# Will this change to a Trainium2 kernel pass its check?

The kernel runs 3 model parts in a row (pythia1b, helium, granmoe) on the 8 cores of one Trainium2 chip. It is written with Tile and Bass and kept as a source tree under src/, which a build step joins into one file. The check builds it, runs it in the instruction-level simulator with the race detector on, and compares the outputs with a reference. The source before the change passes.

## The change

~~~diff
--- a/src/common/fold.py
+++ b/src/common/fold.py
@@ -1,14 +1,9 @@
 from src.common import matmul
 from src.common.names import ALU
-from src.common.order import wait
 def parts(k, bank, out, parts_, *marks):
     return matmul.group(k, bank, out, [(k.use(k.ident)[:], part) for part in parts_], *marks)
-def parts_on_dve(k, s, acc, parts_):
+def parts_on_dve(k, acc, recv):
     nc = k.nc
-    m = k.dve.up(nc.vector.tensor_tensor(out=acc[:], in0=parts_[0], in1=parts_[1], op=ALU.add))
-    for part in parts_[2:]:
-        m = k.dve.up(nc.vector.tensor_tensor(out=acc[:], in0=acc[:], in1=part, op=ALU.add), after=m)
-    s.frees(m, acc)
-    wait(nc.vector, m)
-    return m
+    first = k.dve.up(nc.vector.tensor_tensor(out=acc[:], in0=recv[:, 0:4, :], in1=recv[:, 4:8, :], op=ALU.add))
+    return first, k.dve.up(nc.vector.tensor_tensor(out=acc[:, 0:2, :], in0=acc[:, 0:2, :], in1=acc[:, 2:4, :], op=ALU.add), after=first)
 
--- a/src/helium/fold.py
+++ b/src/helium/fold.py
@@ -1,8 +1,17 @@
 from src.common import evacuate, fold
+from src.common.names import ALU
 from src.helium.config import ROWS
 def arrived(k, s):
     p = k.he
     s.frees(k.pool.up(k.nc.gpsimd.tensor_copy(out=p.seen[:], in_=p.recv[1][0:1, 0, 0:16])), p.seen, p.recv[1])
+def tile_on_dve(k, s, j):
+    p = k.he
+    acc = k.py.acc[0]
+    done, m = fold.parts_on_dve(k, acc, p.recv[j])
+    there = k.dve.up(k.nc.vector.tensor_tensor(out=p.own[j][:], in0=acc[:, 0, :], in1=acc[:, 1, :], op=ALU.add), after=m)
+    s.frees(done, p.recv[j])
+    s.frees(there, p.own[j], acc)
+    return there
 def tile(k, s, j):
     p = k.he
     bank = k.banks.next(s)
--- a/src/pythia1b/fold.py
+++ b/src/pythia1b/fold.py
@@ -3,11 +3,13 @@
 from src.pythia1b.config import HALF, columns
 def tile_on_dve(k, s, half, j):
     nc, p = k.nc, k.py
-    recv, out = p.recv[half][j], p.own[half][j]
-    done = fold.parts_on_dve(k, s, p.acc, [recv[:, r, :] for r in range(8)])
-    there = k.dve.up(nc.vector.scalar_tensor_tensor(out=out[:], in0=p.acc[:], scalar=p.bias[:, j:j + 1], in1=p.xct[:, j, columns(half)], op0=ALU.add, op1=ALU.add))
+    recv, out, acc = p.recv[half][j], p.own[half][j], p.acc[half]
+    done, m = fold.parts_on_dve(k, acc, recv)
+    m = k.dve.up(nc.vector.tensor_tensor(out=acc[:, 0, :], in0=acc[:, 0, :], in1=acc[:, 1, :], op=ALU.add), after=m)
+    there = k.dve.up(nc.vector.scalar_tensor_tensor(out=out[:], in0=acc[:, 0, :], scalar=p.bias[:, j:j + 1], in1=p.xct[:, j, columns(half)], op0=ALU.add, op1=ALU.add), after=m)
     s.frees(done, recv)
-    s.frees(there, out, p.acc, p.bias, p.xct)
+    s.frees(there, out, acc, p.bias, p.xct)
+    return there
 def tile(k, s, half, j):
     p = k.py
     bank = k.banks.next(s)
--- a/src/pythia1b/mix.py
+++ b/src/pythia1b/mix.py
@@ -25,7 +25,7 @@
         bank = k.banks.next(s)
         pairs = [(p.v[0:n, j, m * P:(m + 1) * P], p.pt[half][0:n, j, :]) for j, n in key_tiles(half)]
         done = matmul.group(k, bank, bank.f[:, 0:HALF], pairs, k.mark["pt", half], k.mark["values"])
-        there = evacuate.copy(k, nc.vector, bank, done, p.mix[half][:, m, :], bank.f[:, 0:HALF])
+        there = evacuate.copy(k, nc.scalar, bank, done, p.mix[half][:, m, :], bank.f[:, 0:HALF])
     k.mark["mix", half] = there
     s.frees(there, p.mix[half])
     s.frees(done, p.v, p.pt[half])
--- a/src/pythia1b/norm.py
+++ b/src/pythia1b/norm.py
@@ -7,6 +7,14 @@
     for c in range(4):
         m = k.dve.up(nc.vector.bn_stats(out=p.stats[:, i, c, :], in_=p.x[i][:, 512 * c:512 * c + 512]))
     return k.dve.up(nc.vector.bn_aggr(out=p.var[:, i, :], in_=p.stats[:, i]), after=m)
+def statistics_on_act(k, s):
+    nc, p = k.nc, k.py
+    act = nc.scalar
+    m = k.act.up(act.activation(out=p.junk[:], in_=p.x[2][:], func=ACT.Copy, accum_out=p.sums[:, 0:1]))
+    m = k.act.up(act.activation(out=p.mv[:, 1, 2:3], in_=p.sums[:, 0:1], func=ACT.Copy, scale=-1.0 / 2048), after=m)
+    m = k.act.up(act.activation(out=p.junk[:], in_=p.x[2][:], func=ACT.Square, bias=p.mv[:, 1, 2:3], scale=1.0, accum_out=p.sums[:, 1:2]), after=m)
+    s.frees(m, p.junk, p.sums)
+    return m
 def turn(k, s, i, h, reader):
     nc, p = k.nc, k.py
     bank = k.banks.next(s)
@@ -33,11 +41,14 @@
         if i < 2:
             warm.fill(k, s, (6, 16)[i])
     return vectors, more
-def root(k, s, m):
+def root(k, s, first, last):
     nc, p = k.nc, k.py
-    wait(nc.scalar, m)
-    rooted = k.act.up(nc.scalar.activation(out=p.mv[:, 0, :], in_=p.var[:, :, 1], func=ACT.Sqrt, bias=setup.eps_column(k, EPS), scale=1.0))
-    k.dve.up(nc.vector.tensor_scalar_mul(p.mv[:, 1, :], p.var[:, :, 0], -1.0), after=m)
+    eps = setup.eps_column(k, EPS)
+    wait(nc.scalar, first)
+    k.act.up(nc.scalar.activation(out=p.mv[:, 0, 0:2], in_=p.var[:, :, 1], func=ACT.Sqrt, bias=eps, scale=1.0))
+    rooted = k.act.up(nc.scalar.activation(out=p.mv[:, 0, 2:3], in_=p.sums[:, 1:2], func=ACT.Sqrt, bias=eps, scale=1.0 / 2048), after=last)
+    nc.scalar.preload_act_table(ACT.Exp)
+    k.dve.up(nc.vector.tensor_scalar_mul(p.mv[:, 1, 0:2], p.var[:, :, 0], -1.0), after=first)
     m = k.dve.up(nc.vector.reciprocal(out=p.mv[:, 0, :], in_=p.mv[:, 0, :]), after=rooted)
     m = k.dve.up(nc.vector.tensor_copy(out=p.split[:, :, 0, :], in_=p.mv[:]), after=m)
     m = k.dve.up(nc.vector.tensor_tensor(out=p.split[:, :, 1, :], in0=p.mv[:], in1=p.split[:, :, 0, :], op=ALU.subtract), after=m)
@@ -46,7 +57,7 @@
 def spread(k, s, m):
     nc, p = k.nc, k.py
     marks = []
-    for v, out, engine in ((1, p.mean, nc.vector), (0, p.root, nc.scalar)):
+    for v, out, engine in ((1, p.mean, nc.scalar), (0, p.root, nc.scalar)):
         bank = k.banks.next(s)
         wait(nc.tensor, bank.free, m)
         for i in range(3):
--- a/src/pythia1b/plan.py
+++ b/src/pythia1b/plan.py
@@ -13,9 +13,11 @@
         self.w_o = a("mlp", 0, "w_o", [P, 2, 2048], BF, (0, 10))
         self.w_up = [a("mlp", 8192 * (1 + i), f"w_up{i}", [P, 4, 1024], BF, (0, 6)) for i in range(4)]
         self.w_down = [a("mlp", 8192 * (5 + i), f"w_down{i}", [P, 2, 2048], BF, (0, 10)) for i in range(4)]
-        self.stats = a("att", 14208, "stats", [P, 3, 4, 6], F32, (1, 2))
+        self.stats = a("att", 14208, "stats", [P, 2, 4, 6], F32, (1, 2))
+        self.sums = a("att", 14400, "sums", [P, 2], F32, (1, 2))
+        self.junk = a("att", 5376, "junk", [P, 2048], BF, (1, 1))
         self.mv = a("att", 14496, "mv", [P, 2, 3], F32, (1, 2))
-        self.var = a("att", 14528, "var", [P, 3, 2], F32, (1, 2))
+        self.var = a("att", 14528, "var", [P, 2, 2], F32, (1, 2))
         self.split = a("att", 14560, "split", [P, 2, 2, 3], BF, (1, 2))
         self.mean = a("part", 6144, "mean_bc", [P, ROWS], F32, (2, 7))
         self.root = a("part", 7680, "root_bc", [P, ROWS], F32, (2, 7))
@@ -46,7 +48,7 @@
         self.y = [a("late", 6144 + 3072 * j, f"y{j}", [P, 8, HALF], BF, (0, 10)) for j in range(2)]
         self.own = [[a("small", 6144 + 768 * (1 - h) + 384 * j, f"own{h}{j}", [P, HALF], BF, (5, 11)) for j in range(2)] for h in range(2)]
         self.seen = a("const", 1824, "seen", [1, 16], BF, (0, 1))
-        self.acc = a("small", 9472, "acc", [P, HALF], F32, (6, 6))
+        self.acc = [a("early", 24576, "acc0", [P, 4, HALF], F32, (10, 10)), a("early", 56320, "acc1", [P, 4, HALF], F32, (6, 6))]
         self.rows = [[a("mlp", 16384 + 4096 * j, f"rows0{j}", [Q, 2, 8, P], BF, (10, 11)) for j in range(2)], a("small", 8448, "rows1", [Q, 2, 1, 256], BF, (6, 11))]
         self.late_rows = k.nc.dram_tensor("late_rows", [Q, 2, 8, 256], BF)
 
--- a/src/pythia1b/project.py
+++ b/src/pythia1b/project.py
@@ -52,13 +52,11 @@
     ready = [gain(k, p.ha, "pythia1b_g_a", c, nc.scalar if c in ON_ACT else nc.vector) for c in range(K)]
     wait(nc.tensor, more)
     keys = products(k, s, "w_k", (0, 1), ready)
-    norm.statistics(k, 1)
-    stats = norm.statistics(k, 2)
-    for c in range(0, K, 2):
-        hm_act = gain(k, p.hm, "pythia1b_g_m", c, nc.scalar)
-    split = norm.root(k, s, stats)
-    for c in range(1, K, 2):
-        hm_dve = gain(k, p.hm, "pythia1b_g_m", c, nc.vector)
+    stats = norm.statistics(k, 1), norm.statistics_on_act(k, s)
+    for c in range(K):
+        hm = gain(k, p.hm, "pythia1b_g_m", c, nc.vector)
+        if c == 7:
+            split = norm.root(k, s, *stats)
     vectors = k.vectors[1].turn(s)
     (q0,) = products(k, s, "w_q", (0,))
     spread = norm.spread(k, s, split)
@@ -76,11 +74,11 @@
     (v1,) = products(k, s, "w_v", (1,))
     turned_q = rotary.turn(k, s, p.q, q_0, swapped, angles)
     values = [finish(k, s, 4 + j, *v, p.vt[:, j, :], k.col("pythia1b_b_v", j), 1.0, spread) for j, v in enumerate((v0, v1))]
-    s.frees(hm_act, p.xt, p.hm)
-    s.frees(hm_dve, p.xt, p.hm)
+    s.frees(hm, p.xt, p.hm)
     s.frees(ready[15], p.xt)
     s.frees(ready[14], p.xt)
-    s.frees(stats, *p.x, p.stats)
+    s.frees(stats[0], *p.x, p.stats)
+    s.frees(stats[1], p.x[2])
     s.frees(v1[1], p.ha, p.w_v)
     s.frees(keys[1][1], p.w_k)
     s.frees(q1[1], p.w_q)
--- a/src/pythia1b/rotary.py
+++ b/src/pythia1b/rotary.py
@@ -8,10 +8,11 @@
 def turn(k, s, t, there, swap, angles):
     nc, p = k.nc, k.py
     bank, swapped = swap
-    wait(nc.vector, there, angles, k.mark.get("turned"))
-    a = k.dve.up(nc.vector.tensor_tensor(out=p.turn[:, 0, :], in0=t[0:TURNED, 0, :], in1=p.cos[:], op=ALU.mult))
-    wait(nc.vector, swapped)
+    wait(nc.gpsimd, there, angles, k.mark.get("turned"))
+    own = k.pool.up(nc.gpsimd.tensor_tensor(out=p.turn[:, 0, :], in0=t[0:TURNED, 0, :], in1=p.cos[:], op=ALU.mult))
+    wait(nc.vector, swapped, angles, k.mark.get("turned"))
     bank.free = k.dve.up(nc.vector.tensor_tensor(out=p.turn[:, 1, :], in0=bank.f[0:TURNED, 0:ROWS], in1=p.sin[:], op=ALU.mult))
-    k.mark["turned"] = k.dve.up(nc.vector.tensor_tensor(out=t[0:TURNED, 0, :], in0=p.turn[:, 0, :], in1=p.turn[:, 1, :], op=ALU.add), after=bank.free)
+    wait(nc.gpsimd, own, bank.free)
+    k.mark["turned"] = k.pool.up(nc.gpsimd.tensor_tensor(out=t[0:TURNED, 0, :], in0=p.turn[:, 0, :], in1=p.turn[:, 1, :], op=ALU.add))
     return k.mark["turned"]
 
--- a/src/pythia1b/scores.py
+++ b/src/pythia1b/scores.py
@@ -1,5 +1,4 @@
 from src.common import softmax
-from src.common.names import ACT
 from src.common.order import wait
 from src.pythia1b.config import HEAD_TILES, Q
 def tile(k, s, i):
@@ -19,7 +18,6 @@
     k.mark["p", i] = there = softmax.divide(k, *powers_)
     s.frees(there, k.py.p[i], k.py.soft)
 def emit(k, s):
-    k.nc.scalar.preload_act_table(ACT.Exp)
     made = {i: tile(k, s, i) for i in (2, 3, 0, 1)}
     k.mark["scores"] = made[1][1]
     s.frees(made[1][1], k.mask)
--- a/src/pythia1b/tables.py
+++ b/src/pythia1b/tables.py
@@ -8,7 +8,7 @@
     done = transpose.into(k, bank, pairs, Q)
     for h, t in enumerate((p.cos, p.sin)):
         src = bank.b[64 * h:64 * h + 64, 0:ROWS].rearrange("e (r q) -> e q r", r=4)
-        there = evacuate.copy(k, nc.vector, bank, done, t[:].rearrange("e (q r) -> e q r", r=4), src)
+        there = evacuate.copy(k, nc.scalar, bank, done, t[:].rearrange("e (q r) -> e q r", r=4), src)
         s.frees(there, t)
     s.frees(done, p.angles)
     return there
--- a/src/schedule.py
+++ b/src/schedule.py
@@ -81,23 +81,22 @@
         up.tiles(k, s, EARLY, (0,))
         wait(k.nc.vector, k.mark["hid", EARLY, 0])
         fold.tile_on_dve(k, s, LATE, 0)
-        up.tiles(k, s, EARLY, (1, 2, 3, 4))
+        up.tiles(k, s, EARLY, (1, 2))
     k.x.gather_tiles(p.y[0][:], p.own[LATE][0][:])
     with Section(k) as s:
         fold.tile(k, s, LATE, 1)
     k.x.gather_tiles(p.y[1][:], p.own[LATE][1][:])
     with Section(k) as s:
-        up.tiles(k, s, EARLY, (5, 6))
-        wait(k.nc.sync, k.mark["hid", EARLY, 6])
+        up.tiles(k, s, EARLY, (3, 4))
+        wait(k.nc.sync, k.mark["hid", EARLY, 4])
         k.stream.run(s, helium_load.gate_up(k, 1))
-        up.tiles(k, s, EARLY, (7,))
+        up.tiles(k, s, EARLY, (5, 6, 7))
         rows.turn(k, s, p.own[LATE], (0, 1), p.rows[LATE], p.rows[LATE][:, :, 0])
     rows.send(k, p.late_rows, p.rows[LATE])
 def helium(k):
     with Section(k) as s:
         k.nc.scalar.preload_act_table(ACT.Sqrt)
         gains = helium_norm.gains(k, s)
-        down.tiles(k, s, EARLY, EVEN[:5], k.nc.scalar)
         total = helium_norm.squares(k, s)
         first = [gate.first_products(k, s, gains), *(gate.products(k, s, f) for f in (1, 2))]
         root = helium_norm.root(k, s, total)
@@ -112,7 +111,6 @@
         k.stream.run(s, granmoe_load.cache(k, "k"))
         k.stream.run(s, granmoe_load.projections(k))
     with Section(k) as s:
-        down.tiles(k, s, EARLY, EVEN[5:6])
         helium_down.tiles(k, s, range(8))
     k.x.scatter_parts(k.he.recv[0][:], k.he.part[0][:])
     with Section(k) as s:
@@ -128,40 +126,39 @@
     k.x.scatter_parts(he.recv[1][:], he.part[1][:])
     with Section(k) as s:
         k.nc.scalar.preload_act_table(ACT.Sqrt)
-        down.tiles(k, s, EARLY, EVEN[6:])
-    k.x.scatter_parts(p.recv[EARLY][0][:], p.part[EARLY][0][:])
-    with Section(k) as s:
-        down.tiles(k, s, EARLY, ODD[:2])
+        down.tiles(k, s, EARLY, EVEN[:5])
         h, squared = granmoe_norm.rows(k, s)
         wait(k.nc.sync, h)
         root = granmoe_norm.root(k, s, squared)
         there = granmoe_project.emit(k, s, h, root)
-        down.tiles(k, s, EARLY, ODD[2:4])
+        down.tiles(k, s, EARLY, EVEN[5:])
+    k.x.scatter_parts(p.recv[EARLY][0][:], p.part[EARLY][0][:])
     out = k.outs[0]
     rows.store(k, [ENG.SP], [(k.nc.sync, p.rows[LATE][:, :, 0], out[192:384, 0:256]),
                             (k.nc.sync, p.late_rows[:, :, 1:8].rearrange("p t r f -> p t (r f)"), out[192:384, 256:])])
     with Section(k) as s:
         new, _ = granmoe_project.turn(k, s, there)
         k.stream.run(s, granmoe_load.cache(k, "v")[2:])
-        folded = helium_fold.tile(k, s, 1)
-        down.tiles(k, s, EARLY, ODD[4:5])
+        down.tiles(k, s, EARLY, ODD[:2])
+        folded = helium_fold.tile_on_dve(k, s, 1)
+        down.tiles(k, s, EARLY, ODD[2:4])
         rows.turn(k, s, he.own, (0, 1), he.rows, he.rows[:, :, :, 0], folded)
         helium_fold.arrived(k, s)
     rows.send_tiles(k, he.rows)
     with Section(k) as s:
-        down.tiles(k, s, EARLY, ODD[5:])
+        down.tiles(k, s, EARLY, ODD[4:])
     k.x.scatter_parts(p.recv[EARLY][1][:], p.part[EARLY][1][:])
     with Section(k) as s:
         turned = keys.pairs(k, s, range(12))
         there = granmoe_scores.emit(k, s, turned)
-        folded = fold.tile(k, s, EARLY, 0)
+        folded = fold.tile_on_dve(k, s, EARLY, 0)
         there = granmoe_mix.turn(k, s, there)
         rows.turn(k, s, p.own[EARLY], (0,), p.rows[EARLY][0], p.rows[EARLY][0][:, :, 0], folded)
     rows.send(k, p.rows[EARLY][0], p.rows[EARLY][0])
     with Section(k) as s:
         there = granmoe_mix.values(k, s, there, new)
+        output.project(k, s, there)
         folded = fold.tile(k, s, EARLY, 1)
-        output.project(k, s, there)
     output.send(k)
     with Section(k) as s:
         rows.turn(k, s, p.own[EARLY], (1,), p.rows[EARLY][1], p.rows[EARLY][1][:, :, 0], folded)
~~~

## Review

The diff moves memory in src/pythia1b/plan.py: it adds sums, junk and two acc tiles, and shrinks stats and var. The question for this file is which tiles are placed at the same arena offsets as junk, sums, acc0 and acc1, and what the last pair of numbers of each tile says about its lifetime.

~~~text
$ cat -n src/pythia1b/plan.py | sed -n '1,60p'
1	from src.common.names import BF, F32, P
2	from src.pythia1b.config import FF_TILES, HALF, K, Q, ROWS
3	class Plan:
4	    def __init__(self, k):
5	        a = k.arena.place
6	        self.w_k = a("early", 0, "w_k", [P, K, 256], BF, (0, 2))
7	        self.w_q = a("early", 8192, "w_q", [P, K, 256], BF, (0, 2))
8	        self.w_v = a("early", 16384, "w_v", [P, K, 256], BF, (0, 2))
9	        self.x = [a("early", 24576 + 4096 * i, f"x{i}", [P, 2048], BF, (0, 1)) for i in range(3)]
10	        self.xt = a("early", 36864, "xt", [P, K, ROWS], BF, (1, 2))
11	        self.ha = a("early", 49152, "ha", [P, K, ROWS + 2], BF, (1, 2))
12	        self.hm = a("hm", 0, "hm", [P, K, ROWS + 2], BF, (1, 6))
13	        self.w_o = a("mlp", 0, "w_o", [P, 2, 2048], BF, (0, 10))
14	        self.w_up = [a("mlp", 8192 * (1 + i), f"w_up{i}", [P, 4, 1024], BF, (0, 6)) for i in range(4)]
15	        self.w_down = [a("mlp", 8192 * (5 + i), f"w_down{i}", [P, 2, 2048], BF, (0, 10)) for i in range(4)]
16	        self.stats = a("att", 14208, "stats", [P, 3, 4, 6], F32, (1, 2))
17	        self.mv = a("att", 14496, "mv", [P, 2, 3], F32, (1, 2))
18	        self.var = a("att", 14528, "var", [P, 3, 2], F32, (1, 2))
19	        self.split = a("att", 14560, "split", [P, 2, 2, 3], BF, (1, 2))
20	        self.mean = a("part", 6144, "mean_bc", [P, ROWS], F32, (2, 7))
21	        self.root = a("part", 7680, "root_bc", [P, ROWS], F32, (2, 7))
22	        self.tmp = [a("part", 9216 + 1536 * i, f"tmp{i}", [P, ROWS], F32, (2, 2)) for i in range(2)]
23	        self.pre = [a("part", 9216 + 768 * i, f"pre{i}", [P, HALF], F32, (3, 6)) for i in range(4)]
24	        self.folded = a("const", 1632, "folded", [P, 14, 2], F32, (2, 6))
25	        self.up_bias = a("const", 1760, "up_bias", [P, FF_TILES, 2], F32, (2, 6))
26	        self.soft = a("const", 1536, "soft", [Q, 4, 4], F32, (3, 4))
27	        self.bias = a("const", 1600, "bias_od", [P, 2], F32, (0, 11))
28	        self.xc = a("att", 2304, "xc", [P, 3, 256], BF, (1, 6))
29	        self.angle_rows = a("att", 1536, "angle_rows", [Q, 2, P], BF, (0, 1))
30	        self.angles = a("part", 2048, "angles", [Q, 4, 4, 32], BF, (0, 2))
31	        self.xct = a("att", 0, "xct", [P, 2, ROWS], BF, (0, 11))
32	        self.cos = a("att", 3840, "cos", [64, ROWS], BF, (0, 2))
33	        self.sin = a("att", 4608, "sin", [64, ROWS], BF, (0, 2))
34	        self.k = a("att", 5376, "k", [P, 2, ROWS], BF, (2, 4))
35	        self.q = a("att", 6912, "q", [P, 2, ROWS], BF, (2, 4))
36	        self.v = a("att", 8448, "v", [P, 3, 256], BF, (2, 4))
37	        self.vt = a("part", 0, "vt", [P, 2, ROWS], BF, (2, 4))
38	        self.turn = a("att", 9984, "turn", [64, 2, ROWS], F32, (2, 2))
39	        self.p = [a("att", 9984 + 768 * i, f"p{i}", [Q, ROWS], BF, (3, 4)) for i in range(4)]
40	        self.pt = [a("att", 3840, "pt_early", [P, 2, HALF], BF, (4, 4)), a("att", 13056, "pt_late", [P, 3, HALF], BF, (4, 4))]
41	        self.mix = [a("att", 1536, "mix_early", [P, 2, HALF], BF, (4, 10)), a("att", 4608, "mix_late", [P, 2, HALF], BF, (4, 5))]
42	        self.hid = [[a("hid", 3072 * (1 - h) + 384 * f, f"hid{h}{f}", [P, HALF], BF, (4, 5) if h else (6, 10)) for f in range(FF_TILES)] for h in range(2)]
43	        self.part = [[a("part", 3072 * j, f"part{h}{j}", [P, 8, HALF], BF, (5, 6) if h else (7, 11)) for j in range(2)] for h in range(2)]
44	        self.recv = [None, [a("late", 3072 * j, f"recv1{j}", [P, 8, HALF], BF, (0, 6)) for j in range(2)]]
45	        self.recv[0] = [a(*at, f"recv0{j}", [P, 8, HALF], BF, life) for j, (at, life) in enumerate(((("att", 2304), (7, 11)), (("mlp", 24576), (10, 11))))]
46	        self.y = [a("late", 6144 + 3072 * j, f"y{j}", [P, 8, HALF], BF, (0, 10)) for j in range(2)]
47	        self.own = [[a("small", 6144 + 768 * (1 - h) + 384 * j, f"own{h}{j}", [P, HALF], BF, (5, 11)) for j in range(2)] for h in range(2)]
48	        self.seen = a("const", 1824, "seen", [1, 16], BF, (0, 1))
49	        self.acc = a("small", 9472, "acc", [P, HALF], F32, (6, 6))
50	        self.rows = [[a("mlp", 16384 + 4096 * j, f"rows0{j}", [Q, 2, 8, P], BF, (10, 11)) for j in range(2)], a("small", 8448, "rows1", [Q, 2, 1, 256], BF, (6, 11))]
51	        self.late_rows = k.nc.dram_tensor("late_rows", [Q, 2, 8, 256], BF)
~~~

The listing is the plan before the change. Against it, the diff places junk at att 5376 with life (1, 1), on bytes of k, q and v with life (2, 4); sums at 14400 lies right behind the shrunk stats; acc0 and acc1 lie in early with lives 10 and 6. The question for src/pythia1b/project.py, which the diff edits, is in what order statistics, gains, root, spread and the writes of k, q and v are emitted, and which marks each of them takes.

~~~text
$ cat -n src/pythia1b/project.py | sed -n '1,80p'
1	from src.common import evacuate, matmul, transpose
2	from src.common.names import ACT, ALU, P
3	from src.common.order import wait
4	from src.pythia1b import norm, rotary, tables
5	from src.pythia1b.config import K, ROWS, SCALE
6	ALL = slice(0, ROWS)
7	ON_ACT = (6, 9, 12, 15)
8	N = ROWS + 2
9	def gain(k, out, name, c, engine):
10	    nc, p = k.nc, k.py
11	    wait(engine, *(k.mark["xt", i, c // 8] for i in range(3)))
12	    if engine is nc.scalar:
13	        return k.act.up(engine.activation(out=out[:, c, ALL], in_=p.xt[:, c, :], func=ACT.Copy, scale=k.col(name, c)))
14	    return k.dve.up(nc.vector.tensor_scalar_mul(out[:, c, ALL], p.xt[:, c, :], k.col(name, c)))
15	def products(k, s, name, tiles, marks=None):
16	    nc, p = k.nc, k.py
17	    w = {"w_k": p.w_k, "w_q": p.w_q, "w_v": p.w_v}[name]
18	    banks = [k.banks.next(s) for _ in tiles]
19	    wait(nc.tensor, *(bank.free for bank in banks))
20	    for c in range(K):
21	        wait(nc.tensor, marks and marks[c], k.mark[name, c // 4])
22	        for bank, m in zip(banks, tiles):
23	            inst = nc.tensor.matmul(bank.f[:, 0:N], lhsT=w[:, c, m * P:(m + 1) * P], rhs=p.ha[:, c, :], start=c == 0, stop=c == K - 1)
24	    done = k.pe.up(inst)
25	    return [(bank, done) for bank in banks]
26	def finish(k, s, slot, bank, done, out, bias, scale, spread):
27	    nc, p = k.nc, k.py
28	    tmp, column = p.tmp[slot % 2], p.folded[:, slot, 1:2]
29	    wait(nc.vector, done, k.mark.get(("tmp", slot % 2)))
30	    summed = k.dve.up(nc.vector.tensor_scalar(out=column, in0=bank.f[:, ROWS + 1:ROWS + 2], scalar1=bias, scalar2=scale, op0=ALU.add, op1=ALU.mult))
31	    m = norm.centre(k, bank, done, ROWS, ALL, tmp, bank.f[:, ROWS:ROWS + 1], *spread)
32	    wait(nc.scalar, m)
33	    there = k.act.up(nc.scalar.activation(out=out, in_=tmp[:], func=ACT.Identity, bias=column, scale=scale))
34	    k.mark["tmp", slot % 2] = there
35	    s.frees(summed, p.folded)
36	    s.frees(m, p.mean, p.root)
37	    s.frees(there, tmp, p.folded)
38	    return there
39	def turn_values(k, s):
40	    nc, p = k.nc, k.py
41	    bank = k.banks.next(s)
42	    pairs = [(bank.b[:, P * (2 * i + j):P * (2 * i + j + 1)], p.vt[:, j, P * i:P * (i + 1)]) for i in range(3) for j in range(2)]
43	    done = transpose.into(k, bank, pairs, P)
44	    there = evacuate.copy(k, nc.vector, bank, done, p.v[:].rearrange("p i e -> p (i e)"), bank.b[:, 0:6 * P])
45	    s.frees(done, p.vt)
46	    s.frees(there, p.v)
47	    k.mark["values"] = there
48	def emit(k, s, vectors, more):
49	    nc, p = k.nc, k.py
50	    for engine in (nc.vector, nc.scalar):
51	        wait(engine, vectors)
52	    ready = [gain(k, p.ha, "pythia1b_g_a", c, nc.scalar if c in ON_ACT else nc.vector) for c in range(K)]
53	    wait(nc.tensor, more)
54	    keys = products(k, s, "w_k", (0, 1), ready)
55	    norm.statistics(k, 1)
56	    stats = norm.statistics(k, 2)
57	    for c in range(0, K, 2):
58	        hm_act = gain(k, p.hm, "pythia1b_g_m", c, nc.scalar)
59	    split = norm.root(k, s, stats)
60	    for c in range(1, K, 2):
61	        hm_dve = gain(k, p.hm, "pythia1b_g_m", c, nc.vector)
62	    vectors = k.vectors[1].turn(s)
63	    (q0,) = products(k, s, "w_q", (0,))
64	    spread = norm.spread(k, s, split)
65	    (q1,) = products(k, s, "w_q", (1,))
66	    wait(nc.vector, vectors)
67	    tables.up_bias(k, s, vectors)
68	    k0, k1 = (finish(k, s, j, *keys[j], p.k[:, j, :], k.col("pythia1b_b_k", j), 1.0, spread) for j in range(2))
69	    angles = tables.angles(k, s)
70	    q_0 = finish(k, s, 2, *q0, p.q[:, 0, :], k.col("pythia1b_b_q", 0), SCALE, spread)
71	    swapped = rotary.swap(k, s, p.k, k0)
72	    (v0,) = products(k, s, "w_v", (0,))
73	    turned_k = rotary.turn(k, s, p.k, k0, swapped, angles)
74	    q_1 = finish(k, s, 3, *q1, p.q[:, 1, :], k.col("pythia1b_b_q", 1), SCALE, spread)
75	    swapped = rotary.swap(k, s, p.q, q_0)
76	    (v1,) = products(k, s, "w_v", (1,))
77	    turned_q = rotary.turn(k, s, p.q, q_0, swapped, angles)
78	    values = [finish(k, s, 4 + j, *v, p.vt[:, j, :], k.col("pythia1b_b_v", j), 1.0, spread) for j, v in enumerate((v0, v1))]
79	    s.frees(hm_act, p.xt, p.hm)
80	    s.frees(hm_dve, p.xt, p.hm)
~~~

Lines 48 to 80 give the order: gains, statistics, root, spread, finish, angles and rotary.turn stand in one emit, and finish passes spread on to norm.centre. For src/pythia1b/norm.py, which the diff edits, the question is where centre waits for mean and root now that nc.scalar writes both, and how statistics, root and spread order var, mv and split.

~~~text
$ cat -n src/pythia1b/norm.py | sed -n '1,80p'
1	from src.common import evacuate, matmul, setup, transpose, warm
2	from src.common.names import ACT, ALU, P
3	from src.common.order import wait
4	from src.pythia1b.config import EPS, K, ROWS
5	def statistics(k, i):
6	    nc, p = k.nc, k.py
7	    for c in range(4):
8	        m = k.dve.up(nc.vector.bn_stats(out=p.stats[:, i, c, :], in_=p.x[i][:, 512 * c:512 * c + 512]))
9	    return k.dve.up(nc.vector.bn_aggr(out=p.var[:, i, :], in_=p.stats[:, i]), after=m)
10	def turn(k, s, i, h, reader):
11	    nc, p = k.nc, k.py
12	    bank = k.banks.next(s)
13	    first = lambda c: 512 * (2 * h + c // 4) + c % 4
14	    pairs = [(bank.b[:, c * P:(c + 1) * P], p.x[i][:, first(c):first(c) + 509:4]) for c in range(8)]
15	    done = transpose.into(k, bank, pairs, P)
16	    k.mark["xt", i, h] = evacuate.copy(k, reader, bank, done, p.xt[:, 8 * h:8 * h + 8, i * P:(i + 1) * P], bank.b.rearrange("p (c t) -> p c t", c=8))
17	    s.frees(bank.free, p.xt)
18	    return done
19	def emit(k, s):
20	    nc, p = k.nc, k.py
21	    act, dve = nc.scalar, nc.vector
22	    warm.fill(k, s, 20)
23	    statistics(k, 0)
24	    for i in range(3):
25	        turned = [turn(k, s, i, h, dve if i == 2 and h == 0 else act) for h in range(2)]
26	        s.frees(turned[1], p.x[i])
27	        if i == 1:
28	            vectors = k.vectors[0].turn(s)
29	            for t, at in ((p.ha, 0), (p.hm, 32)):
30	                cols = k.vectors[0].cols[:, at:at + 2 * K].rearrange("p (v c) -> p c v", v=2)
31	                more = k.dve.up(dve.tensor_copy(out=t[:, :, ROWS:], in_=cols), after=vectors)
32	                s.frees(more, t)
33	        if i < 2:
34	            warm.fill(k, s, (6, 16)[i])
35	    return vectors, more
36	def root(k, s, m):
37	    nc, p = k.nc, k.py
38	    wait(nc.scalar, m)
39	    rooted = k.act.up(nc.scalar.activation(out=p.mv[:, 0, :], in_=p.var[:, :, 1], func=ACT.Sqrt, bias=setup.eps_column(k, EPS), scale=1.0))
40	    k.dve.up(nc.vector.tensor_scalar_mul(p.mv[:, 1, :], p.var[:, :, 0], -1.0), after=m)
41	    m = k.dve.up(nc.vector.reciprocal(out=p.mv[:, 0, :], in_=p.mv[:, 0, :]), after=rooted)
42	    m = k.dve.up(nc.vector.tensor_copy(out=p.split[:, :, 0, :], in_=p.mv[:]), after=m)
43	    m = k.dve.up(nc.vector.tensor_tensor(out=p.split[:, :, 1, :], in0=p.mv[:], in1=p.split[:, :, 0, :], op=ALU.subtract), after=m)
44	    s.frees(m, p.var, p.mv, p.split)
45	    return m
46	def spread(k, s, m):
47	    nc, p = k.nc, k.py
48	    marks = []
49	    for v, out, engine in ((1, p.mean, nc.vector), (0, p.root, nc.scalar)):
50	        bank = k.banks.next(s)
51	        wait(nc.tensor, bank.free, m)
52	        for i in range(3):
53	            for part in range(2):
54	                column = p.split[:, v, part, i:i + 1].to_broadcast([P, P])
55	                inst = nc.tensor.matmul(bank.f[:, P * i:P * (i + 1)], lhsT=column, rhs=k.use(k.ident)[:], start=part == 0, stop=part == 1)
56	        done = k.pe.up(inst)
57	        marks.append(evacuate.copy(k, engine, bank, done, out[:], bank.f[:, 0:ROWS]))
58	        s.frees(done, p.split)
59	        s.frees(marks[-1], out)
60	    return marks
61	def centre(k, bank, done, n, rows, tmp, weight, *marks):
62	    nc, p = k.nc, k.py
63	    wait(nc.vector, done, *marks)
64	    bank.free = m = k.dve.up(nc.vector.scalar_tensor_tensor(out=tmp[:, 0:n], in0=p.mean[:, rows], scalar=weight, in1=bank.f[:, 0:n], op0=ALU.mult, op1=ALU.add))
65	    return k.dve.up(nc.vector.tensor_tensor(out=tmp[:, 0:n], in0=tmp[:, 0:n], in1=p.root[:, rows], op=ALU.mult), after=m)
~~~

The lines closed the read of mean and root: centre waits on both marks at norm.py line 63. Hazards open now: junk, written by nc.scalar, under k, q and v; sums, freed before root reads it; acc0 and acc1 in early; marks of rotary.turn. From the calls place and frees, the question is which files define the arena, the Section and frees.

~~~text
$ grep -rnE 'def place|def frees|class Section|class Arena|class Counter|def up\(|def wait|def use\(|def next\(|Arena\(|def group|def copy|tile_release|\.release\(' src
src/common/evacuate.py:3:def copy(k, engine, bank, ready, out, in_):
src/common/arena.py:15:class Arena:
src/common/arena.py:28:    def place(self, region, at, name, shape, dtype, phases):
src/common/banks.py:12:    def next(self, section):
src/common/order.py:7:    def up(self, inst, after=None, by=1):
src/common/order.py:19:def wait(engine, *marks):
src/common/order.py:25:class Section:
src/common/order.py:37:    def frees(self, mark, *tensors):
src/common/setup.py:5:def place(k):
src/common/matmul.py:2:def group(k, bank, out, pairs, *marks):
src/common/kernel.py:9:        self.arena = Arena(tc.nc)
src/common/kernel.py:19:    def use(self, constant):
src/build.py:181:    def place(name):
~~~

The matches put Section, frees, up and wait in src/common/order.py and place in src/common/arena.py. For src/common/order.py, the question is what frees records, what the end of a Section waits for, and whether up with after makes an engine wait on a count of its own engine.

~~~text
$ cat -n src/common/order.py | sed -n '1,75p'
1	class Count:
2	    def __init__(self, tc, name):
3	        self.name, self.sem = name, tc.alloc_semaphore(name)
4	        self.n = 0
5	        self.entry = 0
6	        self.seen = {}
7	    def up(self, inst, after=None, by=1):
8	        if after is not None and after[1] > after[0].entry:
9	            inst.wait_op(after[0].sem, after[1] - after[0].entry, "sem-ge")
10	        inst.then_inc(self.sem, by)
11	        self.n += by
12	        return self, self.n
13	def flat(marks):
14	    for mark in marks:
15	        if isinstance(mark, list):
16	            yield from flat(mark)
17	        elif mark is not None:
18	            yield mark
19	def wait(engine, *marks):
20	    for mark in flat(marks):
21	        count, value = mark
22	        if value > count.entry and value > count.seen.get(engine, 0):
23	            engine.wait_ge(count.sem, value - count.entry)
24	            count.seen[engine] = value
25	class Section:
26	    def __init__(self, k):
27	        self.k, self.done, self.last, self.constants = k, {}, {}, {}
28	    def __enter__(self):
29	        for count in self.k.counts:
30	            count.entry = count.n
31	            count.seen = {}
32	        self.guard = self.k.tc.tile_critical(done=self.done)
33	        self.guard.__enter__()
34	        self.banks = {}
35	        self.k.section = self
36	        return self
37	    def frees(self, mark, *tensors):
38	        count, value = mark
39	        assert value > count.entry, "a mark from before this section"
40	        for t in tensors:
41	            before = self.last.get((t.name, count.name))
42	            self.last[t.name, count.name] = (count, max(value, before[1] if before else 0), t)
43	    def __exit__(self, *exc):
44	        if exc[0] is None:
45	            for bank in self.banks.values():
46	                for mark in flat([bank.free]):
47	                    if mark[1] > mark[0].entry:
48	                        self.frees(mark, bank.tensor)
49	            for count, value, t in self.last.values():
50	                self.done.setdefault((count.sem, value - count.entry), []).append(t[:])
51	            for count in self.k.counts:
52	                if count.n > count.entry:
53	                    self.done.setdefault((count.sem, count.n - count.entry), [])
54	            if self.done:
55	                self.done[next(iter(self.done))].extend(t[:] for t in self.constants.values())
56	            self.k.section = None
57	        return self.guard.__exit__(*exc)
~~~

Still open from the matches is how src/common/arena.py treats the phases of a tile. The question for this file is whether place refuses overlapping bytes in overlapping phases, and whether any wait at run time follows from it.

~~~text
$ cat -n src/common/arena.py | sed -n '1,60p'
1	from concourse import mybir
2	from src.common.names import BF, F32
3	REGIONS = {
4	    "const": 2752,
5	    "late": 12288,
6	    "small": 12064,
7	    "mlp": 73728,
8	    "early": 61504,
9	    "hm": 12352,
10	    "att": 14592,
11	    "hid": 6144,
12	    "part": 12288,
13	    "tail": 5120,
14	}
15	class Arena:
16	    def __init__(self, nc):
17	        self.nc = nc
18	        self.base, at = (nc.sbuf_base + 31) // 32 * 32, 0
19	        self.guard = nc.sbuf_tensor("arena", [128, sum(REGIONS.values())], mybir.dt.uint8)
20	        self.guard.__enter__()
21	        self.start = {}
22	        for name, size in REGIONS.items():
23	            self.start[name] = at
24	            at += size
25	        self.placed = []
26	    def close(self):
27	        self.guard.__exit__(None, None, None)
28	    def place(self, region, at, name, shape, dtype, phases):
29	        size = {BF: 2, F32: 4}[dtype]
30	        for n in shape[1:]:
31	            size *= n
32	        assert at % 32 == 0 and at + size <= REGIONS[region], (name, at, size, REGIONS[region])
33	        lo = self.start[region] + at
34	        for other, a, b, life in self.placed:
35	            if lo < b and a < lo + size:
36	                assert phases[0] > life[1] or life[0] > phases[1], f"{name} {phases} meets {other} {life}"
37	        self.placed.append((name, lo, lo + size, phases))
38	        return self.nc.alloc_sbuf_tensor_at(name, shape, dtype, offset=self.base + lo)
~~~

order.py shows that frees only records the last mark per tile and count, handed to tile_critical at the end, and arena.py line 36 refuses only overlapping declared phases. The diff places acc0 and acc1 in early and junk and sums in att. The question is which tiles of every plan lie in early, att or small, at which offsets and phases.

~~~text
$ grep -rnE '"(early|att|small)",|"early"|phase|acc\b' src
src/common/arena.py:8:    "early": 61504,
src/common/arena.py:28:    def place(self, region, at, name, shape, dtype, phases):
src/common/arena.py:36:                assert phases[0] > life[1] or life[0] > phases[1], f"{name} {phases} meets {other} {life}"
src/common/arena.py:37:        self.placed.append((name, lo, lo + size, phases))
src/common/fold.py:6:def parts_on_dve(k, s, acc, parts_):
src/common/fold.py:8:    m = k.dve.up(nc.vector.tensor_tensor(out=acc[:], in0=parts_[0], in1=parts_[1], op=ALU.add))
src/common/fold.py:10:        m = k.dve.up(nc.vector.tensor_tensor(out=acc[:], in0=acc[:], in1=part, op=ALU.add), after=m)
src/common/fold.py:11:    s.frees(m, acc)
src/pythia1b/plan.py:6:        self.w_k = a("early", 0, "w_k", [P, K, 256], BF, (0, 2))
src/pythia1b/plan.py:7:        self.w_q = a("early", 8192, "w_q", [P, K, 256], BF, (0, 2))
src/pythia1b/plan.py:8:        self.w_v = a("early", 16384, "w_v", [P, K, 256], BF, (0, 2))
src/pythia1b/plan.py:9:        self.x = [a("early", 24576 + 4096 * i, f"x{i}", [P, 2048], BF, (0, 1)) for i in range(3)]
src/pythia1b/plan.py:10:        self.xt = a("early", 36864, "xt", [P, K, ROWS], BF, (1, 2))
src/pythia1b/plan.py:11:        self.ha = a("early", 49152, "ha", [P, K, ROWS + 2], BF, (1, 2))
src/pythia1b/plan.py:16:        self.stats = a("att", 14208, "stats", [P, 3, 4, 6], F32, (1, 2))
src/pythia1b/plan.py:17:        self.mv = a("att", 14496, "mv", [P, 2, 3], F32, (1, 2))
src/pythia1b/plan.py:18:        self.var = a("att", 14528, "var", [P, 3, 2], F32, (1, 2))
src/pythia1b/plan.py:19:        self.split = a("att", 14560, "split", [P, 2, 2, 3], BF, (1, 2))
src/pythia1b/plan.py:28:        self.xc = a("att", 2304, "xc", [P, 3, 256], BF, (1, 6))
src/pythia1b/plan.py:29:        self.angle_rows = a("att", 1536, "angle_rows", [Q, 2, P], BF, (0, 1))
src/pythia1b/plan.py:31:        self.xct = a("att", 0, "xct", [P, 2, ROWS], BF, (0, 11))
src/pythia1b/plan.py:32:        self.cos = a("att", 3840, "cos", [64, ROWS], BF, (0, 2))
src/pythia1b/plan.py:33:        self.sin = a("att", 4608, "sin", [64, ROWS], BF, (0, 2))
src/pythia1b/plan.py:34:        self.k = a("att", 5376, "k", [P, 2, ROWS], BF, (2, 4))
src/pythia1b/plan.py:35:        self.q = a("att", 6912, "q", [P, 2, ROWS], BF, (2, 4))
src/pythia1b/plan.py:36:        self.v = a("att", 8448, "v", [P, 3, 256], BF, (2, 4))
src/pythia1b/plan.py:38:        self.turn = a("att", 9984, "turn", [64, 2, ROWS], F32, (2, 2))
src/pythia1b/plan.py:39:        self.p = [a("att", 9984 + 768 * i, f"p{i}", [Q, ROWS], BF, (3, 4)) for i in range(4)]
src/pythia1b/plan.py:40:        self.pt = [a("att", 3840, "pt_early", [P, 2, HALF], BF, (4, 4)), a("att", 13056, "pt_late", [P, 3, HALF], BF, (4, 4))]
src/pythia1b/plan.py:41:        self.mix = [a("att", 1536, "mix_early", [P, 2, HALF], BF, (4, 10)), a("att", 4608, "mix_late", [P, 2, HALF], BF, (4, 5))]
src/pythia1b/plan.py:45:        self.recv[0] = [a(*at, f"recv0{j}", [P, 8, HALF], BF, life) for j, (at, life) in enumerate(((("att", 2304), (7, 11)), (("mlp", 24576), (10, 11))))]
src/pythia1b/plan.py:47:        self.own = [[a("small", 6144 + 768 * (1 - h) + 384 * j, f"own{h}{j}", [P, HALF], BF, (5, 11)) for j in range(2)] for h in range(2)]
src/pythia1b/plan.py:49:        self.acc = a("small", 9472, "acc", [P, HALF], F32, (6, 6))
src/pythia1b/plan.py:50:        self.rows = [[a("mlp", 16384 + 4096 * j, f"rows0{j}", [Q, 2, 8, P], BF, (10, 11)) for j in range(2)], a("small", 8448, "rows1", [Q, 2, 1, 256], BF, (6, 11))]
src/pythia1b/fold.py:7:    done = fold.parts_on_dve(k, s, p.acc, [recv[:, r, :] for r in range(8)])
src/pythia1b/fold.py:8:    there = k.dve.up(nc.vector.scalar_tensor_tensor(out=out[:], in0=p.acc[:], scalar=p.bias[:, j:j + 1], in1=p.xct[:, j, columns(half)], op0=ALU.add, op1=ALU.add))
src/pythia1b/fold.py:10:    s.frees(there, out, p.acc, p.bias, p.xct)
src/granmoe/plan.py:9:        self.sel = a("small", 384, "g_sel", [P, 2, P], BF, (0, 6))
src/granmoe/plan.py:10:        self.swp = a("small", 896, "g_swp", [P, 2, P], BF, (0, 6))
src/granmoe/plan.py:15:        self.v = [a("att", 5376 + 3072 * j, f"g_v{j}", [P, 24, 64], BF, (5, 10)) for j in range(3)]
(68 lines in all)
~~~

The lines show k, q and v of phases 2 to 4 on the att bytes where the diff puts junk (5376 to 9472), and g_v on those bytes from phase 5. In rotary.turn, the first product and the sum move to nc.gpsimd, and the second product stays on nc.vector. The question is which other tiles lie in early, and who else issues on gpsimd or raises k.pool.

~~~text
$ grep -rnE '"early"|gpsimd|k\.pool|self\.pool|ENG\.Pool|"turned"' src
src/schedule.py:40:        wait(k.nc.gpsimd, k.mark["x", 2])
src/schedule.py:41:        s.frees(k.pool.up(k.nc.gpsimd.memset(k.py.seen[:], 0.0)), k.py.seen)
src/common/arena.py:8:    "early": 61504,
src/common/constants.py:3:    nc.gpsimd.memset(t, 1.0)
src/common/constants.py:5:    nc.gpsimd.affine_select(out=t, in_=t, pattern=[[-1, n]], compare_op=ALU.is_equal, fill=0.0, base=0, channel_multiplier=1)
src/common/constants.py:7:    nc.gpsimd.memset(t, 0.0)
src/common/constants.py:8:    nc.gpsimd.affine_select(out=t, in_=t, pattern=[[-1, 2 * rows]], compare_op=ALU.is_ge, fill=-(2.0**100), base=0, channel_multiplier=1)
src/common/constants.py:10:    nc.gpsimd.memset(t, 0.0)
src/common/constants.py:12:    nc.gpsimd.affine_select(out=t, in_=t, pattern=[[-1, n]], compare_op=ALU.not_equal, fill=-1.0, base=-half, channel_multiplier=1)
src/common/constants.py:13:    nc.gpsimd.affine_select(out=t, in_=t, pattern=[[-1, n]], compare_op=ALU.not_equal, fill=1.0, base=half, channel_multiplier=1)
src/common/exchange.py:26:        for arm in self.k.tc.SwitchCoreId([ENG.Pool], n=ARMS):
src/common/kernel.py:11:        self.pe, self.act, self.dve, self.pool = (Count(tc, n) for n in ("pe", "act", "dve", "pool"))
src/common/kernel.py:14:        self.counts = [self.pe, self.act, self.dve, self.pool, *self.small, *self.stream.lanes]
src/pythia1b/plan.py:6:        self.w_k = a("early", 0, "w_k", [P, K, 256], BF, (0, 2))
src/pythia1b/plan.py:7:        self.w_q = a("early", 8192, "w_q", [P, K, 256], BF, (0, 2))
src/pythia1b/plan.py:8:        self.w_v = a("early", 16384, "w_v", [P, K, 256], BF, (0, 2))
src/pythia1b/plan.py:9:        self.x = [a("early", 24576 + 4096 * i, f"x{i}", [P, 2048], BF, (0, 1)) for i in range(3)]
src/pythia1b/plan.py:10:        self.xt = a("early", 36864, "xt", [P, K, ROWS], BF, (1, 2))
src/pythia1b/plan.py:11:        self.ha = a("early", 49152, "ha", [P, K, ROWS + 2], BF, (1, 2))
src/pythia1b/load.py:12:    p, pool = k.py, k.nc.gpsimd
src/pythia1b/rotary.py:11:    wait(nc.vector, there, angles, k.mark.get("turned"))
src/pythia1b/rotary.py:15:    k.mark["turned"] = k.dve.up(nc.vector.tensor_tensor(out=t[0:TURNED, 0, :], in0=p.turn[:, 0, :], in1=p.turn[:, 1, :], op=ALU.add), after=bank.free)
src/pythia1b/rotary.py:16:    return k.mark["turned"]
src/granmoe/plan.py:16:        self.kt = a("early", 0, "g_kt", [P, PAIRS, KEYS], BF, (9, 10))
src/granmoe/plan.py:18:        self.sq = a("early", 14720, "g_sq", [P, K, ROWS], BF, (10, 10))
src/granmoe/plan.py:19:        self.h = a("early", 15104, "g_h", [P, K, ROWS], BF, (10, 10))
src/granmoe/plan.py:20:        self.root = a("early", 15488, "g_root", [P, ROWS], F32, (10, 10))
src/granmoe/plan.py:21:        self.qkv = a("early", 15584, "g_qkv", [P, 2, ROWS], BF, (10, 10))
src/granmoe/plan.py:22:        self.qb = a("early", 15680, "g_qb", [P, PAIRS * 52], BF, (10, 10))
src/granmoe/plan.py:23:        self.vn = a("early", 16928, "g_vn", [ROWS, 64], BF, (10, 10))
src/granmoe/plan.py:24:        self.p = a("early", 17056, "g_p", [48, KEYS], BF, (10, 10))
src/granmoe/plan.py:25:        self.pt = a("early", 17728, "g_pt", [P, 3, 48], BF, (10, 10))
src/granmoe/plan.py:26:        self.mix = a("early", 18016, "g_mix", [P, ROWS], BF, (10, 10))
src/granmoe/plan.py:27:        self.y2 = a("early", 18112, "g_y2", [P, K, ROWS], BF, (11, 11))
src/granmoe/plan.py:28:        self.rows = a("early", 18496, "g_rows", [ROWS, 1024], BF, (11, 11))
src/granmoe/plan.py:29:        self.soft = a("early", 20544, "g_soft", [48, 4], F32, (10, 10))
src/granmoe/rotation.py:13:    nc.gpsimd.memset(p.sel[:], 0.0)
src/granmoe/rotation.py:14:    nc.gpsimd.memset(p.swp[:], 0.0)
src/granmoe/rotation.py:19:                nc.gpsimd.affine_select(out=out, in_=out, pattern=[[-1, hi - lo]], compare_op=ALU.not_equal, fill=fill, base=base - 64 * g, channel_multiplier=1)
src/granmoe/rotation.py:22:        nc.gpsimd.tensor_tensor(out=blocks, in0=blocks, in1=p.angles[:, 32 * i:32 * i + 32].unsqueeze(1).to_broadcast([P, 8, 32]), op=ALU.mult)
(50 lines in all)
~~~

Among the 40 of 50 lines shown, granmoe tiles in early end at 20560, below acc0, and k.pool is raised at schedule.py line 41; the helium lines did not appear, so that half stays open. For src/schedule.py, the question is which Section holds project.emit, what stands ahead on gpsimd, and how acc1's fold sits against helium loads.

~~~text
$ cat -n src/schedule.py | sed -n '34,112p'
34	    with Section(k) as s:
35	        load.rows(k, s)
36	        k.nc.scalar.preload_act_table(ACT.Sqrt)
37	        k.stream.batch(s, k.small[5], load.angles(k) + granmoe_load.angles(k), k.nc.scalar)
38	        k.stream.batch(s, k.small[0], k.vectors[0].loads(), k.nc.sync)
39	        k.stream.batch(s, k.small[1], k.vectors[1].loads(), k.nc.sync)
40	        wait(k.nc.gpsimd, k.mark["x", 2])
41	        s.frees(k.pool.up(k.nc.gpsimd.memset(k.py.seen[:], 0.0)), k.py.seen)
42	def first_rows(k):
43	    load.own_columns(k)
44	    with Section(k) as s:
45	        for name, marks in zip(("w_k", "w_q", "w_v"), (k.stream.run(s, w) for w in load.projections(k))):
46	            for i, mark in enumerate(marks):
47	                k.mark[name, i] = mark
48	        k.stream.run(s, load.weights(k))
49	        vectors, more = norm.emit(k, s)
50	        project.emit(k, s, vectors, more)
51	def attention_and_late_rows(k):
52	    p = k.py
53	    with Section(k) as s:
54	        k.stream.run(s, helium_load.gate_up(k, 0))
55	        rest = scores.emit(k, s)
56	        up.tiles(k, s, LATE, (0,))
57	        project.turn_values(k, s)
58	        for one in rest:
59	            scores.divide(k, s, *one)
60	        up.tiles(k, s, LATE, (1, 2))
61	        mix.turn(k, s, LATE)
62	        up.tiles(k, s, LATE, (3,))
63	        mix.values(k, s, LATE)
64	        up.tiles(k, s, LATE, (4,))
65	        mix.turn(k, s, EARLY)
66	        up.tiles(k, s, LATE, (5,))
67	        mix.values(k, s, EARLY)
68	        up.tiles(k, s, LATE, (6, 7))
69	        s.frees(k.mark["scores"], p.q, p.k)
70	    with Section(k) as s:
71	        tables.residual(k, s)
72	        rotation.spread(k, s)
73	    rotation.emit(k)
74	    for j, which in enumerate((EVEN, ODD)):
75	        with Section(k) as s:
76	            down.tiles(k, s, LATE, which)
77	        k.x.scatter_parts(p.recv[LATE][j][:], p.part[LATE][j][:])
78	def late_exchange(k):
79	    p = k.py
80	    with Section(k) as s:
81	        up.tiles(k, s, EARLY, (0,))
82	        wait(k.nc.vector, k.mark["hid", EARLY, 0])
83	        fold.tile_on_dve(k, s, LATE, 0)
84	        up.tiles(k, s, EARLY, (1, 2, 3, 4))
85	    k.x.gather_tiles(p.y[0][:], p.own[LATE][0][:])
86	    with Section(k) as s:
87	        fold.tile(k, s, LATE, 1)
88	    k.x.gather_tiles(p.y[1][:], p.own[LATE][1][:])
89	    with Section(k) as s:
90	        up.tiles(k, s, EARLY, (5, 6))
91	        wait(k.nc.sync, k.mark["hid", EARLY, 6])
92	        k.stream.run(s, helium_load.gate_up(k, 1))
93	        up.tiles(k, s, EARLY, (7,))
94	        rows.turn(k, s, p.own[LATE], (0, 1), p.rows[LATE], p.rows[LATE][:, :, 0])
95	    rows.send(k, p.late_rows, p.rows[LATE])
96	def helium(k):
97	    with Section(k) as s:
98	        k.nc.scalar.preload_act_table(ACT.Sqrt)
99	        gains = helium_norm.gains(k, s)
100	        down.tiles(k, s, EARLY, EVEN[:5], k.nc.scalar)
101	        total = helium_norm.squares(k, s)
102	        first = [gate.first_products(k, s, gains), *(gate.products(k, s, f) for f in (1, 2))]
103	        root = helium_norm.root(k, s, total)
104	        for f, made in enumerate(first):
105	            gate.finish(k, s, f, *made, root)
106	        gate.tiles(k, s, (3,), root)
107	    with Section(k) as s:
108	        gate.tiles(k, s, (4, 5, 6), root)
109	        keys.pad(k, s)
110	        k.stream.run(s, helium_load.down(k))
111	        k.stream.run(s, granmoe_load.output(k))
112	        k.stream.run(s, granmoe_load.cache(k, "k"))
~~~

schedule.py lines 49 and 50 put norm.emit and project.emit in one Section, with scores in the next; gpsimd's memset at line 41 precedes them. The helium loads at lines 54 and 92 leave acc0 and acc1 open. For src/helium/plan.py, beside the changed helium fold, the question is what lies in early at which phases, and whether recv has the width of acc0.

~~~text
$ cat -n src/helium/plan.py | sed -n '1,60p'
1	from src.common.names import BF, F32, P
2	from src.helium.config import FF, K, PARTS, ROWS
3	class Plan:
4	    def __init__(self, k):
5	        a = k.arena.place
6	        self.w_gate = [a("early", at, f"w_gate{i}", [P, K, PARTS[i][1]], BF, (3, 8)) for i, at in enumerate((0, 32768))]
7	        self.w_up = [a("early", at, f"h_w_up{i}", [P, K, PARTS[i][1]], BF, (3, 8)) for i, at in enumerate((16384, 44544))]
8	        self.w_down = [a("mlp", 8192 * (1 + i), f"h_w_down{i}", [P, 2, 2048], BF, (8, 9)) for i in range(3)]
9	        self.w_down.append(a("mlp", 32768, "h_w_down3", [P, 1, 2048], BF, (8, 9)))
10	        self.g = [a("early", 56320 + 768 * i, f"g{i}", [P, ROWS], F32, (8, 8)) for i in range(2)]
11	        self.u = [a("early", 57856 + 768 * i, f"u{i}", [P, ROWS], F32, (8, 8)) for i in range(2)]
12	        self.root = a("early", 59392, "root", [P, ROWS], F32, (8, 8))
13	        self.sq = [a("hm", 9216 + 1536 * i, f"sq{i}", [P, 4, ROWS], BF, (8, 8)) for i in range(2)]
14	        self.acc = a("small", 9472, "h_acc", [P, 2, ROWS], F32, (8, 8))
15	        self.sums = a("small", 11008, "h_sums", [P, ROWS], BF, (8, 8))
16	        self.seen = a("small", 9472, "h_seen", [1, 16], BF, (10, 10))
17	        self.h = [a("part", 6144 + 3072 * j, f"h{j}", [P, 8, ROWS], BF, (8, 8)) for j in range(2)]
18	        self.hid = [a("hid", 384 * f, f"h_hid{f}", [P, ROWS], BF, (8, 9)) for f in range(len(FF))]
19	        self.part = [a("part", 6144 + 3072 * j, f"h_part{j}", [P, 8, ROWS], BF, (9, 10)) for j in range(2)]
20	        self.recv = [a("late", 3072 * j, f"h_recv{j}", [P, 8, ROWS], BF, (9, 11)) for j in range(2)]
21	        self.own = [a("small", 7680 + 384 * j, f"h_own{j}", [P, ROWS], BF, (10, 11)) for j in range(2)]
22	        self.rows = a("mlp", 8192, "h_rows", [96, 2, 2, 8, P], BF, (10, 11))
~~~

The helium plan answers both: 768 bytes per F32 row and 384 per BF row give recv the 192 columns of acc0, its early tiles of phases 3 to 8 end before acc0's phase 10, and w_up1 ends at 56320, where acc1 begins. From project.py line 80 on, the question is which marks free k, q, turn, cos and sin, now that rotary.turn ends on gpsimd.

~~~text
$ cat -n src/pythia1b/project.py | sed -n '79,110p'
79	    s.frees(hm_act, p.xt, p.hm)
80	    s.frees(hm_dve, p.xt, p.hm)
81	    s.frees(ready[15], p.xt)
82	    s.frees(ready[14], p.xt)
83	    s.frees(stats, *p.x, p.stats)
84	    s.frees(v1[1], p.ha, p.w_v)
85	    s.frees(keys[1][1], p.w_k)
86	    s.frees(q1[1], p.w_q)
87	    s.frees(k1, p.k)
88	    s.frees(turned_k, p.k)
89	    s.frees(turned_q, p.q, p.cos, p.sin, p.turn)
90	    s.frees(q_1, p.q)
91	    s.frees(values[1], p.vt)
92	    s.frees(v1[1], k.swap)
~~~

Lines 87 to 90 free k by k1 and turned_k, and turn, cos and sin by turned_q, which follows both operands through the gpsimd waits. Still open is statistics_on_act: it writes no value to sums before its two activations with accum_out. The question is what the docs say of accum_out, whether it overwrites or adds.

~~~text
$ grep -rnE 'accum_out|accumulat.*activation|activation.*accumulat|tile_critical\(|overlapping' docs
(library or docs, not printed)
~~~

The docs matches did not show whether accum_out overwrites sums. That point and junk beside k in one Section stay open. The question is whether the changed kernel passes.

## Verdict

1. The change moves statistics of x[2], rotary work, evacuations and folds between engines, adds junk, sums, acc0 and acc1, and delays down tiles.
2. rotary.turn: all three operations ran on DVE, already with waits; now two of them run on gpsimd, with waits between the two engines. gpsimd waits there, angles and turned, then own and bank.free; DVE waits swapped, angles and turned before turn[:, 1]. project.py 88-89 free k, q and turn by the gpsimd marks.
3. mean and root: centre waits both marks (norm.py 63), so ACT as writer is covered.
4. junk (att 5376 to 9472) meets k, q and v. k and q are written by finish after spread, hence after rooted, which waits last; turn_values writes v in the next Section. How Tile treats junk and k released from one Section was not read: open.
5. sums is freed before root reads it. g_v2 (11520 to 14592, phase 5) also covers mv, freed by a DVE mark after rooted.
6. acc1 starts at 56320, where h_w_up1 ends (44544 + 11776, likely 368 columns); g and u come in phase 8. acc0 (24576, phase 10) lies above the granmoe tiles and follows helium's phase 8. recv has 192 columns, matching HALF.
7. The riskiest point is accum_out: overwriting, and where its wait lands, were not read. It is open, but likely sound. Exchange order is unchanged in the diff. Result: likely passes.

Forecast: passes.

## The check

~~~text
tile_stack_pythia1b_helium_granmoe.py: 49 modules, 1495 lines
Relative error of output 0 in the simulator: 3.685e-03
Relative error of output 1 in the simulator: 4.546e-03
Relative error of output 2 in the simulator: 4.607e-03
1 passed
~~~

## What the pass rests on

The check passed all three outputs. The one tile p.turn is now written by nc.vector and read by nc.gpsimd for both k and q, so the wait for turned on nc.vector weighs most. The question for src/pythia1b/rotary.py is whether swap or any other line in it waits for turned and would order the second product of nc.vector by another way.

~~~text
$ cat -n src/pythia1b/rotary.py | sed -n '1,20p'
1	from src.common import matmul
2	from src.common.names import ALU
3	from src.common.order import wait
4	from src.pythia1b.config import ROWS, TURNED
5	def swap(k, s, t, there):
6	    bank = k.banks.next(s)
7	    return bank, matmul.group(k, bank, bank.f[0:TURNED, 0:ROWS], [(k.swap[:], t[0:TURNED, 0, :])], there)
8	def turn(k, s, t, there, swap, angles):
9	    nc, p = k.nc, k.py
10	    bank, swapped = swap
11	    wait(nc.gpsimd, there, angles, k.mark.get("turned"))
12	    own = k.pool.up(nc.gpsimd.tensor_tensor(out=p.turn[:, 0, :], in0=t[0:TURNED, 0, :], in1=p.cos[:], op=ALU.mult))
13	    wait(nc.vector, swapped, angles, k.mark.get("turned"))
14	    bank.free = k.dve.up(nc.vector.tensor_tensor(out=p.turn[:, 1, :], in0=bank.f[0:TURNED, 0:ROWS], in1=p.sin[:], op=ALU.mult))
15	    wait(nc.gpsimd, own, bank.free)
16	    k.mark["turned"] = k.pool.up(nc.gpsimd.tensor_tensor(out=t[0:TURNED, 0, :], in0=p.turn[:, 0, :], in1=p.turn[:, 1, :], op=ALU.add))
17	    return k.mark["turned"]
~~~

No other line of rotary.py orders the second product of nc.vector: swap waits on the mark there, and project.py passes it q_0, an nc.scalar mark. Line 13 alone in this file holds nc.vector behind the gpsimd sum of line 16. The question is whether taking turned out of line 13 makes the check fail, and under which name.

The turned mark in line 13 makes nc.vector wait, before the q product overwrites p.turn[:, 1, :], until the gpsimd sum for k has read that half of the single turn tile. Before the change both ran on nc.vector. Without it, the q product waits for swapped and angles; no printed wait there leads back to the k sum. The kernel should fail with a RaceCondition on turn between the gpsimd read and the nc.vector write.

~~~diff
--- a/src/pythia1b/rotary.py
+++ b/src/pythia1b/rotary.py
@@ -10,7 +10,7 @@
     bank, swapped = swap
     wait(nc.gpsimd, there, angles, k.mark.get("turned"))
     own = k.pool.up(nc.gpsimd.tensor_tensor(out=p.turn[:, 0, :], in0=t[0:TURNED, 0, :], in1=p.cos[:], op=ALU.mult))
-    wait(nc.vector, swapped, angles, k.mark.get("turned"))
+    wait(nc.vector, swapped, angles)
     bank.free = k.dve.up(nc.vector.tensor_tensor(out=p.turn[:, 1, :], in0=bank.f[0:TURNED, 0:ROWS], in1=p.sin[:], op=ALU.mult))
     wait(nc.gpsimd, own, bank.free)
     k.mark["turned"] = k.pool.up(nc.gpsimd.tensor_tensor(out=t[0:TURNED, 0, :], in0=p.turn[:, 0, :], in1=p.turn[:, 1, :], op=ALU.add))
~~~

The build likely succeeds, and the simulator run should stop with a RaceCondition on the tile turn, between the gpsimd sum of line 16 for k and the nc.vector product of line 14 for q.

~~~text
tile_stack_pythia1b_helium_granmoe.py: 49 modules, 1495 lines
E   concourse.bass_interp.WorkerRaceCondition: Worker process crashed during simulation: 1 (exit code 1), 2 (exit code 1), 3 (exit code 1), 4 (exit code 1), 5 (exit code 1), 6 (exit code 1), 7 (exit code 1), 8 (exit code 1)
E   Worker 1 raised bass_rust.RaceCondition: Single-core race (core 0)
E   WRITE(timed_kernel/turn_149) without proper synchronization with prior op READ(timed_kernel/turn_149) which is Pool instruction #21, but this WRITE is only synchronized with Pool instructions through #18.
E   Prior Instruction I-703 :  PL TensorTensor wait:S[dve]>=59 out=[dt.bfloat16@timed_kernel/k_145_set:[[768, 64], [1, 384]]] in=[dt.float32@timed_kernel/turn_149_set:[[768, 64], [1, 384]], dt.float32@timed_kernel/turn_149_set+384:[[768, 64], [1, 384]]] op=AluOpType.add  update:S[pool]++1 layer=timed_kernel
E   Current Instruction I-732 : DVE TensorTensor wait:S[pe]>=20 out=[dt.float32@timed_kernel/turn_149_set+384:[[768, 64], [1, 384]]] in=[dt.float32@bank4_set:[[512, 64], [1, 384]], dt.bfloat16@timed_kernel/sin_144_set:[[384, 64], [1, 384]]] op=AluOpType.mult  update:S[dve]++1 layer=timed_kernel
E   Prior READ AP: PhysicalAccessPattern(ap=[[768, 64], [1, 384]], offset=384, dtype=dt.float32, dynamic_ap_info=None, memref='timed_kernel/turn_149', memsetref='timed_kernel/turn_149_set', shape_register=None, bass_ap=None)
E   Current WRITE AP: PhysicalAccessPattern(ap=[[768, 64], [1, 384]], offset=384, dtype=dt.float32, dynamic_ap_info=None, memref='timed_kernel/turn_149', memsetref='timed_kernel/turn_149_set', shape_register=None, bass_ap=None)
E   Shadow view of prior READ:447
E   Shadow view of current WRITE:447
E   Prior Instruction Traceback:
E     File "test_sim_stack_pythia1b_helium_granmoe.py", line 1161, in test_tile_stack_pythia1b_helium_granmoe
E       _rtest()
E     File "test_sim_stack_pythia1b_helium_granmoe.py", line 867, in test_tile_stack_pythia1b_helium_granmoe
E       _ret = tile_stack_pythia1b_helium_granmoe_kernel(tc, ins, outs)
E     File "src/main.py:15, in tile_stack_pythia1b_helium_granmoe_kernel
E       schedule__run(tc, ins, outs)
E     File "src/schedule.py:25, in schedule__run
E       schedule__first_rows(k)
E     File "src/schedule.py:50, in schedule__first_rows
E       pythia1b_project__emit(k, s, vectors, more)
E     File "src/pythia1b/project.py:71, in pythia1b_project__emit
E       turned_k = pythia1b_rotary__turn(k, s, p.k, k0, swapped, angles)
E     File "src/pythia1b/rotary.py:16, in pythia1b_rotary__turn
E       k.mark["turned"] = k.pool.up(nc.gpsimd.tensor_tensor(out=t[0:pythia1b_config__TURNED, 0, :], in0=p.turn[:, 0, :], in1=p.turn[:, 1, :], op=common_names__ALU.add))
E   Current Instruction Traceback:
E     File "test_sim_stack_pythia1b_helium_granmoe.py", line 1161, in test_tile_stack_pythia1b_helium_granmoe
E       _rtest()
E     File "test_sim_stack_pythia1b_helium_granmoe.py", line 867, in test_tile_stack_pythia1b_helium_granmoe
E       _ret = tile_stack_pythia1b_helium_granmoe_kernel(tc, ins, outs)
E     File "src/main.py:15, in tile_stack_pythia1b_helium_granmoe_kernel
E       schedule__run(tc, ins, outs)
E     File "src/schedule.py:25, in schedule__run
E       schedule__first_rows(k)
E     File "src/schedule.py:50, in schedule__first_rows
E       pythia1b_project__emit(k, s, vectors, more)
E     File "src/pythia1b/project.py:75, in pythia1b_project__emit
E       turned_q = pythia1b_rotary__turn(k, s, p.q, q_0, swapped, angles)
E     File "src/pythia1b/rotary.py:14, in pythia1b_rotary__turn
E       bank.free = k.dve.up(nc.vector.tensor_tensor(out=p.turn[:, 1, :], in0=bank.f[0:pythia1b_config__TURNED, 0:pythia1b_config__ROWS], in1=p.sin[:], op=common_names__ALU.mult))
E   caused by RuntimeError: in instruction I-732: OpDebugInfo(OpDebugInfoData { op_name: None, tensorizer_id: None, filename: Some("tile_stack_pythia1b_helium_granmoe.py"), lineno: Some(1122), bass_funcname: Some("pythia1b_rotary__turn"), kernel_name: Some("test_tile_stack_pythia1b_helium_granmoe:timed_kernel"), 
E   (The other workers' errors are in this exception's `raised`, and on stderr.)
1 failed
~~~

## Why

In src/pythia1b/rotary.py, gpsimd now multiplies into turn[:, 0, :] and adds both halves, while nc.vector still writes turn[:, 1, :]. The k and q calls share the one tile turn. In line 13, nc.vector waits for the turned mark, a count of the pool semaphore, so the q product follows the k sum's read. With that mark taken out, the run stopped with a RaceCondition: the DVE write was synchronized with Pool instructions through #18, while the read was #21. The runs do not isolate the other edits; accum_out and junk beside k were left open in the verdict. In the source before the change and in the version that passed, nc.vector waited for turned before q's product overwrote turn[:, 1, :]; without that wait, the changed kernel raced.

Read before the verdict: src/pythia1b/plan.py:1-60, src/pythia1b/project.py:1-80, src/pythia1b/norm.py:1-80, src/common/order.py:1-75, src/common/arena.py:1-60, src/schedule.py:34-112, src/helium/plan.py:1-60, src/pythia1b/project.py:79-110.
